# Will this change to a Trainium2 kernel pass its check?

The kernel runs 3 model parts in a row (mamba780, stable3, mt5d) on the 8 cores of one Trainium2 chip. It is written with Tile and Bass and kept as a source tree under src/, which a build step joins into one file. The check builds it, runs it in the instruction-level simulator with the race detector on, and compares the outputs with a reference. The source before the change passes.

## The change

~~~diff
--- a/src/common/exchange.py
+++ b/src/common/exchange.py
@@ -1,7 +1,7 @@
 ALL = [list(range(8))]
-def gather(kit, every, mine, pattern):
-    with kit.tc.collective(replica_groups=ALL, shared_outs=[every], sems=1) as link:
-        came = link.sems[0]
-        due = link.remote_dma_broadcast_einops(every, mine, remote_sem=came, repeat=pattern)
-        link.wait_inc(came, due.remote_sem_inc() if hasattr(due, "remote_sem_inc") else due, acquire=[every])
+def gather(kit, *sends):
+    with kit.tc.collective(replica_groups=ALL, shared_outs=[every for every, _, _ in sends], sems=len(sends)) as link:
+        due = [link.remote_dma_broadcast_einops(every, mine, remote_sem=came, repeat=how) for came, (every, mine, how) in zip(link.sems, sends)]
+        for came, inc, (every, _, _) in zip(link.sems, due, sends):
+            link.wait_inc(came, inc, acquire=[every])
 
--- a/src/mamba780/intake.py
+++ b/src/mamba780/intake.py
@@ -10,17 +10,17 @@
     m["x"] = kit.stream.fetch("m.x", [128, D], ins["mamba780_x"][:, :], BF16)
     m["w_z"] = kit.stream.fetch("m.w_z", [128, KD, MINE], rows("w_z"), BF16)
     m["w_pg"] = kit.stream.fetch("m.w_pg", [128, KD, 256], rows("w_u")[:, :, 3072:], BF16)
+    m["g_a"] = small(kit, "g_a", KD, 0, BF16)
+    nc.scalar.dma_start(out=m["g_a"][:], in_=ins["mamba780_g_a"][:].rearrange("(p k) -> p k", k=KD))
+    m["w_dt"] = kit.sbuf("m.w_dt", [128, KD, H], BF16)
+    nc.scalar.dma_start(out=m["w_dt"][:], in_=rows("w_dt"))
+    m["row"] = kit.sbuf("m.row", [1, 2 * H], BF16)
+    for i, name in enumerate(("dt_bias", "a_log")):
+        nc.scalar.dma_start(out=m["row"][:, H * i : H * i + H], in_=ins["mamba780_" + name][:].rearrange("(one h) -> one h", one=1))
     act_pid = nc.scalar.partition_id()
     m["taps_rows"] = kit.sbuf("m.taps", [TAPS, 640], BF16)
     nc.scalar.dma_start(out=m["taps_rows"][:, :MINE], in_=ins["mamba780_taps"][:, ds(act_pid * MINE, MINE)])
     nc.scalar.dma_start(out=m["taps_rows"][:, MINE:], in_=ins["mamba780_taps"][:, 3072:])
-    m["w_dt"] = kit.sbuf("m.w_dt", [128, KD, H], BF16)
-    nc.scalar.dma_start(out=m["w_dt"][:], in_=rows("w_dt"))
-    m["g_a"] = small(kit, "g_a", KD, 0, BF16)
-    nc.scalar.dma_start(out=m["g_a"][:], in_=ins["mamba780_g_a"][:].rearrange("(p k) -> p k", k=KD))
-    m["row"] = kit.sbuf("m.row", [1, 2 * H], BF16)
-    for i, name in enumerate(("dt_bias", "a_log")):
-        nc.scalar.dma_start(out=m["row"][:, H * i : H * i + H], in_=ins["mamba780_" + name][:].rearrange("(one h) -> one h", one=1))
     m["skip"] = kit.sbuf("m.skip", [2, 3], BF16)
     nc.scalar.dma_start(out=m["skip"][:], in_=ins["mamba780_skip"][:].rearrange("(i two) -> two i", two=2))
     m["g_rows"] = kit.sbuf("m.g_rows", [3, 128], BF16)
@@ -48,8 +48,10 @@
     for i in (3, 4, 0, 1, 2):
         for j in range(TAPS):
             tap = columns[:, TAPS * i + j : TAPS * i + j + 1]
-            engine = nc.vector if i >= 3 else nc.gpsimd
-            engine.tensor_scalar(out=m["taps"][:, i, j, :], in0=ident[:], scalar1=tap, scalar2=None, op0=ALU.mult)
+            if i >= 3:
+                nc.vector.tensor_scalar(out=m["taps"][:, i, j, :], in0=ident[:], scalar1=tap, scalar2=None, op0=ALU.mult)
+            else:
+                nc.scalar.activation(out=m["taps"][:, i, j, :], in_=ident[:], func=ACT.Copy, scale=tap)
     m["u"] = kit.sbuf("m.u", [128, 5, TAPS - 1 + 128], BF16)
     nc.vector.memset(m["u"][:, :, : TAPS - 1], 0.0)
 def scalars(kit, m):
--- a/src/mamba780/out.py
+++ b/src/mamba780/out.py
@@ -19,9 +19,9 @@
     return step
 def gather_mix(kit, m):
     m["all"] = kit.sbuf("m.all", [128, 8, 386], BF16)
-    gather(kit, m["all"][:], m["pay"][:], "R p c -> S p R c")
+    gather(kit, (m["all"][:], m["pay"][:], "R p c -> S p R c"))
 def gather_y(kit, m, y0):
-    gather(kit, y0.rearrange("p (r c) -> p r c", r=8), m["y"][:], "R p c -> S p R c")
+    gather(kit, (y0.rearrange("p (r c) -> p r c", r=8), m["y"][:], "R p c -> S p R c"))
 def store(kit, y0):
     kit.nc.sync.dma_start(out=kit.outs[0][:, :], in_=y0)
 
--- a/src/mamba780/plan.py
+++ b/src/mamba780/plan.py
@@ -1,24 +1,25 @@
 from src.common.plan import ACTS, KT0, KT1, V2
+_B = KT1 + 9216
 SBUF = {
     "m.w_pg": (KT0, 6144),
     "m.w_val": (KT0 + 6144, 9216),
     "m.w_z": (KT0 + 15360, 9216),
-    "m.x": (KT1, 3072),
-    "m.xn": (KT1 + 3072, 3072),
-    "m.hT": (KT1 + 6144, 3072),
-    "m.tanh": (KT1 + 9216, 1536),
-    "m.tanh2": (KT1 + 10752, 1536),
-    "m.u2": (KT1 + 12288, 1280),
-    "m.gate2": (KT1 + 13568, 1536),
-    "m.vdt": (KT1 + 15104, 768),
-    "m.w_dt": (KT1 + 15872, 160),
-    "m.taps": (KT1 + 16032, 1280),
-    "m.u": (KT1 + 17312, 1312),
-    "m.diags": (KT1 + 18624, 5120),
-    "m.skips": (KT1 + 23744, 768),
-    "m.g_rows": (KT1 + 24512, 256),
-    "m.row": (KT1 + 24768, 32),
-    "m.skip": (KT1 + 24800, 32),
+    "m.diags": (KT0 + 24576, 5120),
+    "m.tanh": (KT0 + 29696, 1536),
+    "m.tanh2": (KT0 + 31232, 1536),
+    "m.u2": (KT1, 1280),
+    "m.gate2": (KT1 + 1280, 1536),
+    "m.vdt": (KT1 + 2816, 768),
+    "m.w_dt": (KT1 + 3584, 160),
+    "m.taps": (KT1 + 3744, 1280),
+    "m.u": (KT1 + 5024, 1312),
+    "m.skips": (KT1 + 6336, 768),
+    "m.g_rows": (KT1 + 7104, 256),
+    "m.row": (KT1 + 7360, 32),
+    "m.skip": (KT1 + 7392, 32),
+    "m.x": (_B, 3072),
+    "m.xn": (_B + 3072, 3072),
+    "m.hT": (_B + 6144, 3072),
     "m.w_o": (V2, 9216),
     "m.fade": (V2 + 9216, 3072),
     "m.link": (V2 + 12288, 1536),
--- a/src/mt5d/config.py
+++ b/src/mt5d/config.py
@@ -3,10 +3,11 @@
 H = HEADS // PAIRS
 MINE = H * E
 HID = FFN // CORES
+OUT = D // CORES
 KD = D // 128
 RT = SRC // 128
 EPS = 1e-6
 SCALE = 0.125
 FOUR, EIGHT = ("core_a", "core_b"), ("core_a", "core_b", "hbm")
-SHARDS = {f"mt5d_w_{n}": (None, FOUR) for n in ("q", "k", "v", "cq", "ck", "cv")} | {f"mt5d_w_{n}": (None, EIGHT) for n in ("gate", "up")}
+SHARDS = {f"mt5d_w_{n}": (None, FOUR) for n in ("q", "k", "v", "cq", "ck", "cv")} | {f"mt5d_w_{n}": (None, EIGHT) for n in ("gate", "up", "down")}
 
--- a/src/mt5d/ffn.py
+++ b/src/mt5d/ffn.py
@@ -2,13 +2,14 @@
 from src.common.matmul import over_k
 from src.common.pointwise import gelu2
 from src.common.types import ALU, BF16, F32
-from src.mt5d.config import HID, KD, D, T
+from src.mt5d.config import HID, KD, OUT, D, T
 from src.mt5d.stream import HALF, halves
-def hidden(kit, d):
-    nc = kit.nc
-    ps = kit.bank(1, "d_gu", [128, 4, T])
+def project(kit, d):
+    ps = d["gu"] = kit.bank(1, "d_gu", [128, 4, T])
     for i in range(4):
         over_k(kit, ps[:, i, :], [d["w_gu"][:, k, 128 * i : 128 * i + 128] for k in range(KD)], [d["hT"][:, k, :] for k in range(KD)])
+def hidden(kit, d):
+    nc, ps = kit.nc, d["gu"]
     g0, g1, g2, g3 = (kit.sbuf(f"d.g{i}", [128, 2, T], F32) for i in range(4))
     roots = d["R"][:].unsqueeze(1).to_broadcast([128, 2, T])
     nc.vector.tensor_tensor(out=g0[:], in0=ps[:, :2, :], in1=roots, op=ALU.mult)
@@ -18,13 +19,20 @@
     nc.vector.scalar_tensor_tensor(out=d["hid"][:], in0=g3[:], scalar=0.5, in1=g1[:], op0=ALU.mult, op1=ALU.mult)
 def send_hidden(kit, d):
     d["every"] = kit.sbuf("d.all", [128, 8, 2 * T], BF16)
-    gather(kit, d["every"][:], d["hid"][:].rearrange("p i t -> p (i t)"), "R p c -> S p R c")
+    gather(kit, (d["every"][:], d["hid"][:].rearrange("p i t -> p (i t)"), "R p c -> S p R c"))
+def down(kit, d):
+    every = d["every"]
+    ps = kit.bank(1, "d_down", [T, OUT])
+    over_k(kit, ps[:], [every[:, k // 2, T * (k % 2) : T * (k % 2) + T] for k in range(16)], [d["w_down"][:, k, :] for k in range(16)])
+    mine = kit.sbuf("d.down", [T, OUT], BF16)
+    kit.nc.vector.tensor_copy(mine[:], ps[:])
+    d["downs"] = kit.sbuf("d.downs", [T, 8, OUT], BF16)
+    gather(kit, (d["downs"][:], mine[:], "R p c -> S p R c"))
 def finish(kit, d):
-    nc, every = kit.nc, d["every"]
-    y = kit.sbuf("d.y", [T, D], BF16)
+    nc = kit.nc
+    y, downs = kit.sbuf("d.y", [T, D], BF16), d["downs"][:].rearrange("p r c -> p (r c)")
     for half, out in enumerate(halves(d)):
         cols = slice(HALF * half, HALF * half + HALF)
-        over_k(kit, out, [every[:, k // 2, T * (k % 2) : T * (k % 2) + T] for k in range(16)], [d["w_down"][k // 8][:, k % 8, cols] for k in range(16)], first=False)
-        (nc.scalar.copy if half else nc.vector.tensor_copy)(y[:, cols], out)
+        nc.vector.tensor_tensor(out=y[:, cols], in0=out, in1=downs[:, cols], op=ALU.add)
         nc.sync.dma_start(out=kit.outs[2][:, cols], in_=y[:, cols])
 
--- a/src/mt5d/loads.py
+++ b/src/mt5d/loads.py
@@ -1,6 +1,6 @@
 from src.common.matmul import transposes
 from src.common.types import BF16
-from src.mt5d.config import HID, KD, MINE, PAIRS, RT, D
+from src.mt5d.config import HID, KD, MINE, OUT, PAIRS, RT, D
 GAINS = ("g_a", "g_c", "g_m")
 def gains(kit, d):
     d["gain_rows"] = kit.sbuf("d.gain_rows", [3, D], BF16)
@@ -28,7 +28,7 @@
     w = kit.sbuf("d.w_gu", [128, KD, 2 * HID], BF16)
     rows = [kit.ins["mt5d_w_" + name][:, :].rearrange("(p k) n -> p k n", k=KD) for name in ("gate", "up")]
     d["w_gu"] = kit.stream.load(w, *((w[:, :, HID * i : HID * i + HID], rows[i]) for i in range(2)))
-def down(kit, d, half):
-    w = kit.ins["mt5d_w_down"][:, :].rearrange("(k p) n -> p k n", p=128)[:, 8 * half : 8 * half + 8, :]
-    d["w_down"][half] = kit.stream.fetch(f"d.w_down{half}", [128, 8, D], w, BF16)
+def down(kit, d):
+    w = kit.ins["mt5d_w_down"][:, :].rearrange("(k p) n -> p k n", p=128)
+    d["w_down"] = kit.stream.fetch("d.w_down", [128, 16, OUT], w, BF16)
 
--- a/src/mt5d/plan.py
+++ b/src/mt5d/plan.py
@@ -14,8 +14,9 @@
     "d.w_co": (KT2 + 12288, 12288),
     "d.kmT": (KT2 + 24576, 3840),
     "d.vm": (KT2 + 28416, 1920),
-    "d.w_down0": (V0, 12288),
-    "d.w_down1": (V0 + 12288, 12288),
+    "d.w_down": (V0, 3072),
+    "d.down": (V0 + 3072, 192),
+    "d.downs": (V0 + 3264, 1536),
         "d.xn": (WIN + 3072, 1536),
     "d.hT": (WIN + 4608, 1152),
     "d.qT": (WIN + 5760, 576),
--- a/src/mt5d/stream.py
+++ b/src/mt5d/stream.py
@@ -20,7 +20,7 @@
     for k0, k1 in ((0, 3), (3, KD)):
         scale = d[gain][:, k0:k1].unsqueeze(2).to_broadcast([128, k1 - k0, T])
         nc.vector.tensor_tensor(out=d["hT"][:, k0:k1, :], in0=flat[:, k0:k1, :T], in1=scale, op=ALU.mult)
-def roots(kit, d, parts, spread=True):
+def roots(kit, d, parts):
     nc = kit.nc
     ms, rs = small(kit, "ms", 2, 96)[:T, :], small(kit, "rs", 1, 128)[:T, :]
     junk = kit.sbuf("d.junk", [T, HALF], BF16)
@@ -29,11 +29,11 @@
     nc.gpsimd.tensor_scalar(out=rs, in0=ms[:, 0:1], scalar1=ms[:, 1:2], scalar2=EPS, op0=ALU.add, op1=ALU.add)
     nc.gpsimd.tensor_tensor(out=rs, in0=rs, in1=kit.consts.minus_half[:T, :], op=ALU.pow)
     d["rs"] = rs
-    if spread:
-        ps = kit.bank(5, "d_roots", [128, T])
-        d["R"] = kit.sbuf("d.R", [128, T], F32)
-        nc.tensor.matmul(ps[:], lhsT=rs.to_broadcast([T, 128]), rhs=kit.consts.ident32[:T, :T], start=True, stop=True)
-        nc.scalar.copy(d["R"][:], ps[:])
+def roots_row(kit, d):
+    ps = kit.bank(5, "d_roots", [128, T])
+    d["R"] = kit.sbuf("d.R", [128, T], F32)
+    kit.nc.tensor.matmul(ps[:], lhsT=d["rs"].to_broadcast([T, 128]), rhs=kit.consts.ident32[:T, :T], start=True, stop=True)
+    kit.nc.scalar.copy(d["R"][:], ps[:])
 def copied(kit, d):
     x = kit.sbuf("d.xn", [T, D], BF16)
     for i, part in enumerate(halves(d)):
@@ -59,9 +59,9 @@
     kit.nc.gpsimd.memset(d["mixT"][64:, 1, :], 0.0)
     kit.nc.vector.tensor_copy(d["mixT"][:, 0, :], out[:, 0, :])
     kit.nc.scalar.copy(d["mixT"][:64, 1, :], out[:64, 1, :])
-def send_heads(kit, d, place):
+def send_heads(kit, d, place, *more):
     d["every"] = kit.sbuf(place, [128, 8, 2 * T], BF16)
-    gather(kit, d["every"][:], d["mixT"][:].rearrange("p s t -> p (s t)"), "R p c -> S p R c")
+    gather(kit, (d["every"][:], d["mixT"][:].rearrange("p s t -> p (s t)"), "R p c -> S p R c"), *more)
 def add_heads(kit, d, w):
     every = d["every"]
     left = [every[:, 2 * i, :T] for i in range(PAIRS)] + [every[:64, 2 * i, T:] for i in range(PAIRS)]
--- a/src/schedule.py
+++ b/src/schedule.py
@@ -1,62 +1,70 @@
 from src.common.consts import late_consts
+from src.common.exchange import gather
 from src.common.matmul import warm_bank
 from src.common.types import BF16, ORDERED
 from src.mamba780 import decay, intake, mix, out, project
 from src.mt5d import cross, ffn, loads as mt5d_loads, memory, selfattn, stream
 from src.stable3 import keys, loads, norm, out as stable_out, qkv, scores, values
 WIDE = (4, 5, 6, 7)
-def start(kit, m, s):
+def start(kit, m):
     m.update(intake.load(kit))
     intake.load_out(kit, m)
-    loads.pieces(kit, s, "k", 0, 8)
-    for name in "qkv":
-        loads.projection(kit, s, name)
 def mamba780(kit, m, s, d, y0):
+    qkv.window(kit, s, 0)
     warm_bank(kit, 2, 12)
     intake.normed(kit, m)
+    qkv.window(kit, s, 1)
     intake.steps_row(kit, m)
     intake.taps(kit, m)
     loads.vectors(kit, s)
     mt5d_loads.gains(kit, d)
+    warm_bank(kit, 6, 4)
     project.steps(kit, m)
     decay.steps(kit, m)
+    project.channels(kit, m, project.LINKS, 2)
     project.gates(kit, m)
-    project.channels(kit, m, project.LINKS, 2)
+    project.tapped(kit, m, project.LINKS, 2)
     decay.decays(kit, m)
+    project.gated(kit, m)
+    decay.fades(kit, m)
     project.channels(kit, m, project.VALUES, 3)
-    project.tapped(kit, m, project.LINKS, 2)
-    decay.fades(kit, m)
-    project.gated(kit, m)
+    loads.pieces(kit, s, "k", 0, 4)
     intake.scalars(kit, m)
     decay.links(kit, m)
     project.tapped(kit, m, project.VALUES, 3)
     decay.values(kit, m)
     mix.mixed(kit, m)
     out.gather_mix(kit, m)
+    qkv.window(kit, s, 2)
     late_consts(kit)
-    keys.units(kit, s, 0, 16, banks=WIDE)
-    out.output(kit, m)
+    keys.units(kit, s, 0, 10, banks=WIDE)
+    step = out.output(kit, m)
+    kit.stream.hold(step)
+    loads.pieces(kit, s, "k", 4, 8)
+    for name in "qkv":
+        loads.projection(kit, s, name)
     out.gather_y(kit, m, y0)
     norm.scalars(kit, s)
     mt5d_loads.gain_columns(kit, d)
-    keys.units(kit, s, 16, 32, banks=WIDE)
+    keys.units(kit, s, 10, 24, banks=WIDE)
 def stable3(kit, s, d, y0):
     norm.normed(kit, s, y0)
-    qkv.windows(kit, s)
     loads.pieces(kit, s, "k", 8, 12)
-    loads.pieces(kit, s, "v", 0, 4)
     norm.residual(kit, s, y0)
     qkv.project(kit, s, "q")
     qkv.turned(kit, s, "q")
+    keys.units(kit, s, 24, 28, "s")
     qkv.project(kit, s, "k")
     qkv.queries(kit, s)
     qkv.turned(kit, s, "k")
+    keys.units(kit, s, 28, 32, "s")
     qkv.project(kit, s, "v")
     qkv.fresh(kit, s)
+    loads.pieces(kit, s, "v", 0, 8)
     attention(kit, s, d, y0)
-    warm_bank(kit, 4, 12)
+    warm_bank(kit, 4, 14)
     step = stable_out.output(kit, s, 0)
-    stable_out.gather_y(kit, s, 0)
+    gather(kit, stable_out.send_y(kit, s, 0))
     kit.stream.hold(step)
     mt5d_loads.heads(kit, d, "q", "k", "v")
     stable_out.output(kit, s, 1)
@@ -64,7 +72,6 @@
     for name in ("S", "G", "P", "pn", "dg"):
         s[name] = {}
     s["mixT"] = kit.sbuf("s.mixT", [80, 4, 96], BF16)
-    loads.pieces(kit, s, "v", 4, 8)
     scores.scores(kit, s, 0)
     keys.units(kit, s, 32, 36, banks=(0, 1, 6, 7))
     scores.softmax(kit, s, 0)
@@ -91,29 +98,27 @@
     mt5d_loads.outward(kit, d, "o")
     mt5d_loads.memory(kit, d)
     mt5d_loads.heads(kit, d, "ck", "cv")
-    stream.begin(kit, d, y1)
     stream.roots(kit, d, [y1[:, :384], y1[:, 384:]])
     warm_bank(kit, 4, 2)
     selfattn.project(kit, d)
-    warm_bank(kit, 5, 2)
+    stream.roots_row(kit, d)
+    stream.begin(kit, d, y1)
     selfattn.scores(kit, d)
     warm_bank(kit, 1, 12)
     selfattn.softmax(kit, d)
     selfattn.mixed(kit, d)
-    stream.send_heads(kit, d, "d.all")
+    stream.send_heads(kit, d, "d.all", stable_out.send_y(kit, s, 1))
     memory.transposed(kit, d)
     memory.keys(kit, d, 0)
-    memory.keys(kit, d, 1)
     step = stream.add_heads(kit, d, d["w_o"])
     kit.stream.hold(step)
     mt5d_loads.heads(kit, d, "cq")
     mt5d_loads.outward(kit, d, "co")
     mt5d_loads.hidden(kit, d)
-    mt5d_loads.down(kit, d, 0)
-    stable_out.gather_y(kit, s, 1)
-    warm_bank(kit, 2, 3)
+    mt5d_loads.down(kit, d)
+    memory.keys(kit, d, 1)
     stream.turned(kit, d, stream.copied(kit, d), "g_c")
-    stream.roots(kit, d, stream.halves(d), spread=False)
+    stream.roots(kit, d, stream.halves(d))
     for r in range(2):
         memory.values(kit, d, r)
     cross.queries(kit, d)
@@ -121,24 +126,25 @@
         memory.values(kit, d, r)
     cross.attend(kit, d)
     stream.send_heads(kit, d, "d.all2")
-    warm_bank(kit, 2, 18)
-    step = stream.add_heads(kit, d, d["w_co"])
-    kit.stream.hold(step)
-    mt5d_loads.down(kit, d, 1)
+    warm_bank(kit, 2, 14)
+    stream.add_heads(kit, d, d["w_co"])
     stable_out.store(kit, s, 0)
     stable_out.store(kit, s, 1)
     warm_bank(kit, 2, 4)
     stream.turned(kit, d, stream.copied(kit, d), "g_m")
     stream.roots(kit, d, stream.halves(d))
     warm_bank(kit, 3, 2)
+    ffn.project(kit, d)
+    stream.roots_row(kit, d)
     ffn.hidden(kit, d)
     ffn.send_hidden(kit, d)
-    warm_bank(kit, 2, 28)
+    warm_bank(kit, 2, 24)
+    ffn.down(kit, d)
     ffn.finish(kit, d)
 def run(kit):
-    m, s, d = {}, {"raw_k": {}, "raw_v": {}, "kT": {}, "ps": {}}, {"w_down": {}}
+    m, s, d = {}, {"raw_k": {}, "raw_v": {}, "kT": {}, "ps": {}, "win": {}}, {"w_down": {}}
     with kit.tc.manual_schedule(engines=ORDERED):
-        start(kit, m, s)
+        start(kit, m)
         y0 = kit.sbuf("s.y0", [128, 2560], BF16)
         mamba780(kit, m, s, d, y0[:, :1536])
         stable3(kit, s, d, y0)
--- a/src/stable3/out.py
+++ b/src/stable3/out.py
@@ -4,7 +4,7 @@
 from src.stable3.config import NEXT, REST, B, E, H
 def gather_mix(kit, s):
     s["all"] = kit.sbuf("s.all", [E, 8, H, B], BF16)
-    gather(kit, s["all"][:].rearrange("e r h b -> e r (h b)"), s["mixT"][:].rearrange("e h b -> e (h b)"), "R p c -> S p R c")
+    gather(kit, (s["all"][:].rearrange("e r h b -> e r (h b)"), s["mixT"][:].rearrange("e h b -> e (h b)"), "R p c -> S p R c"))
 def output(kit, s, part):
     w, width, at = ((s["w_next"], NEXT, 0), (s["w_rest"], REST, NEXT))[part]
     every = s["all"]
@@ -13,10 +13,9 @@
     y = s[f"y{part}"] = kit.sbuf(f"s.y{part}_", [B, width], BF16)
     kit.nc.vector.tensor_tensor(out=y[:], in0=ps[:], in1=s["res"][:, at : at + width], op=ALU.add)
     return last
-def gather_y(kit, s, part):
-    width = (NEXT, REST)[part]
-    s[f"every{part}"] = kit.sbuf(f"s.every{part}", [B, 8, width], BF16)
-    gather(kit, s[f"every{part}"][:], s[f"y{part}"][:], "R p c -> S p R c")
+def send_y(kit, s, part):
+    s[f"every{part}"] = kit.sbuf(f"s.every{part}", [B, 8, (NEXT, REST)[part]], BF16)
+    return s[f"every{part}"][:], s[f"y{part}"][:], "R p c -> S p R c"
 def store(kit, s, part):
     lo, width = ((0, NEXT), (8 * NEXT, REST))[part]
     kit.nc.sync.dma_start(out=kit.outs[1][:, lo : lo + 8 * width], in_=s[f"every{part}"][:].rearrange("p r c -> p (r c)"))
--- a/src/stable3/plan.py
+++ b/src/stable3/plan.py
@@ -9,7 +9,7 @@
     "s.w_k": (KT2 + 12800, 12800),
     "s.xn": (KT2 + 25600, 3072),
     "s.hT": (KT2 + 28672, 3840),
-    **{f"s.k{i}": (WIN + PIECE * i, PIECE) for i in range(4)},
+    **{f"s.k{i}": (KT1 + 12288 + PIECE * i, PIECE) for i in range(4)},
     **{f"s.k{4 + i}": (V0 + PIECE * i, PIECE) for i in range(4)},
     **{f"s.k{8 + i}": (V2 + PIECE * i, PIECE) for i in range(4)},
     "s.w_v": (V1, 12800),
--- a/src/stable3/qkv.py
+++ b/src/stable3/qkv.py
@@ -1,10 +1,9 @@
 from src.common.matmul import over_k, transposes
 from src.common.types import ALU, BF16, F32
 from src.stable3.config import BLOCKS, KD, MINE, PER, TURN, B, E, H
-def windows(kit, s):
-    s["win"] = [kit.sbuf(f"s.win{i}", [128, 129, 32], BF16) for i in range(BLOCKS)]
-    for win in s["win"]:
-        kit.nc.gpsimd.memset(win[:], 0.0)
+def window(kit, s, i):
+    s["win"][i] = kit.sbuf(f"s.win{i}", [128, 129, 32], BF16)
+    kit.nc.vector.memset(s["win"][i][:], 0.0)
 def project(kit, s, name):
     ps = s["ps"][name] = kit.bank(2 + "qkv".index(name), f"{name}_ps", [B, H, E])
     over_k(kit, ps[:].rearrange("b h e -> b (h e)"), [s["hT"][:, k, :] for k in range(KD)], [s["w_" + name][:, k, :] for k in range(KD)])
~~~

## Review

The diff moves tiles in src/mamba780/plan.py and s.k0 to s.k3 in src/stable3/plan.py, using the base names KT0 and KT1. Which offsets do these names have, and which tiles does every plan place on them?

~~~text
$ grep -rnE 'KT0|KT1|KT2|WIN|\bV0|\bV1|\bV2|ACTS|PIECE' src
src/stable3/plan.py:1:from src.common.plan import ACTS, CONST, KT0, KT1, KT2, V0, V1, V2, WIN
src/stable3/plan.py:2:PIECE = 5120
src/stable3/plan.py:3:_A = ACTS + 6880
src/stable3/plan.py:5:    "s.kT0": (KT0, 32768),
src/stable3/plan.py:6:    "s.kT1": (KT1, 32768),
src/stable3/plan.py:7:    "s.kT2": (KT2, 32768),
src/stable3/plan.py:8:    "s.w_q": (KT2, 12800),
src/stable3/plan.py:9:    "s.w_k": (KT2 + 12800, 12800),
src/stable3/plan.py:10:    "s.xn": (KT2 + 25600, 3072),
src/stable3/plan.py:11:    "s.hT": (KT2 + 28672, 3840),
src/stable3/plan.py:12:    **{f"s.k{i}": (WIN + PIECE * i, PIECE) for i in range(4)},
src/stable3/plan.py:13:    **{f"s.k{4 + i}": (V0 + PIECE * i, PIECE) for i in range(4)},
src/stable3/plan.py:14:    **{f"s.k{8 + i}": (V2 + PIECE * i, PIECE) for i in range(4)},
src/stable3/plan.py:15:    "s.w_v": (V1, 12800),
src/stable3/plan.py:16:    **{f"s.win{i}": (WIN + 8256 * i, 8256) for i in range(3)},
src/stable3/plan.py:17:    **{f"s.v{4 * i + q}": (at + PIECE * q, PIECE) for i, at in enumerate((V0, V1, V2)) for q in range(4)},
src/stable3/plan.py:18:    "s.w_next": (KT0, 6144),
src/stable3/plan.py:19:    "s.w_rest": (KT0 + 6144, 14336),
src/stable3/plan.py:20:    "s.all": (ACTS, 6144),
src/mamba780/plan.py:1:from src.common.plan import ACTS, KT0, KT1, V2
src/mamba780/plan.py:3:    "m.w_pg": (KT0, 6144),
src/mamba780/plan.py:4:    "m.w_val": (KT0 + 6144, 9216),
src/mamba780/plan.py:5:    "m.w_z": (KT0 + 15360, 9216),
src/mamba780/plan.py:6:    "m.x": (KT1, 3072),
src/mamba780/plan.py:7:    "m.xn": (KT1 + 3072, 3072),
src/mamba780/plan.py:8:    "m.hT": (KT1 + 6144, 3072),
src/mamba780/plan.py:9:    "m.tanh": (KT1 + 9216, 1536),
src/mamba780/plan.py:10:    "m.tanh2": (KT1 + 10752, 1536),
src/mamba780/plan.py:11:    "m.u2": (KT1 + 12288, 1280),
src/mamba780/plan.py:12:    "m.gate2": (KT1 + 13568, 1536),
src/mamba780/plan.py:13:    "m.vdt": (KT1 + 15104, 768),
src/mamba780/plan.py:14:    "m.w_dt": (KT1 + 15872, 160),
src/mamba780/plan.py:15:    "m.taps": (KT1 + 16032, 1280),
src/mamba780/plan.py:16:    "m.u": (KT1 + 17312, 1312),
src/mamba780/plan.py:17:    "m.diags": (KT1 + 18624, 5120),
src/mamba780/plan.py:18:    "m.skips": (KT1 + 23744, 768),
src/mamba780/plan.py:19:    "m.g_rows": (KT1 + 24512, 256),
src/mamba780/plan.py:20:    "m.row": (KT1 + 24768, 32),
src/mamba780/plan.py:21:    "m.skip": (KT1 + 24800, 32),
src/mamba780/plan.py:22:    "m.w_o": (V2, 9216),
(85 lines in all)
~~~

The search gave relative places but not the base values: s.k0 to s.k3 would move to KT1 + 12288, inside the 32768 bytes of s.kT1. From that result and the kit.sbuf calls of the diff: where are the bases set, and where are kit.sbuf and its release rules defined?

~~~text
$ grep -rnE '^(KT|WIN|V[0-9]|ACTS|CONST|ORDERED|[A-Z0-9, ]+ =)|def (sbuf|bank|fetch|load|hold|small|pieces|units|piece)|raw_k|kT\b|kT"|win"' src
src/stable3/norm.py:5:def small(kit, name, width, at, dtype=F32):
src/stable3/config.py:1:B, D, HEADS, E, PAST = 96, 2560, 32, 80, 128
src/stable3/config.py:2:CORES = 8
src/stable3/config.py:3:H = HEADS // CORES
src/stable3/config.py:4:MINE = H * E
src/stable3/config.py:5:KD = D // 128
src/stable3/config.py:6:STEPS, CHUNKS = 16, 8
src/stable3/config.py:7:GROUPS, EACH = 8, 2
src/stable3/config.py:8:RUN = 4
src/stable3/config.py:9:BLOCKS, PER = 3, 32
src/stable3/config.py:10:EPS = 1e-6
src/stable3/config.py:11:SCALE = 0.111803399
src/stable3/config.py:12:TURN = 10
src/stable3/config.py:13:ROWS = 32
src/stable3/config.py:14:NEXT, REST = 96, 224
src/stable3/config.py:15:EIGHT = ("core_a", "core_b", "hbm")
src/stable3/config.py:16:SHARDS = {f"stable3_w_{n}": (None, EIGHT) for n in "qkv"} | {f"stable3_{n}_past": (None, EIGHT, None, None) for n in "kv"}
src/stable3/values.py:10:    slots = s["win"][i][:].rearrange("p n w -> p (n w)")
src/stable3/values.py:23:    win = s["win"][i][:].rearrange("p n w -> p (n w)")
src/stable3/plan.py:2:PIECE = 5120
src/stable3/plan.py:4:SBUF = {
src/stable3/scores.py:7:    win = s["win"][i][:E].rearrange("e n w -> e (n w)")
src/stable3/scores.py:12:            keys = s["kT"][i][:, b // 4, :, lane : lane + CHUNKS]
src/stable3/scores.py:15:    nc.tensor.matmul(gram[:], lhsT=s["win"][i][:E, :128, 0], rhs=s["knT"][:, i, :, :].rearrange("e h b -> e (h b)"), start=True, stop=True)
src/stable3/scores.py:37:    nc.vector.memset(s["win"][i][:E, :128, 0], 0.0)
src/stable3/loads.py:14:def piece(kit, s, name, n):
src/stable3/loads.py:17:def pieces(kit, s, name, first, last):
src/stable3/qkv.py:5:    s["win"] = [kit.sbuf(f"s.win{i}", [128, 129, 32], BF16) for i in range(BLOCKS)]
src/stable3/qkv.py:6:    for win in s["win"]:
src/stable3/qkv.py:26:        out, part = s["win"][i][:E, :128, 0].rearrange("e (h b) -> e h b", h=H), qT[:, :, PER * i : PER * i + PER]
src/stable3/qkv.py:31:    kT = kit.bank(1, "kn_t", [E, H, B], BF16)
src/stable3/qkv.py:32:    transposes(kit, kT[:, :, :], [s["k"][:, h, :] for h in range(H)], ident)
src/stable3/qkv.py:33:    nc.vector.tensor_copy(s["knT"][:].rearrange("e i h b -> e h i b"), kT[:].rearrange("e h (i b) -> e h i b", i=BLOCKS))
src/stable3/keys.py:9:        s["kT"][block] = kit.sbuf(f"s.kT{block}", [E, GROUPS, STEPS, 128], BF16)
src/stable3/keys.py:10:    raw = s["raw_k"][group // EACH][:, group % EACH, :]
src/stable3/keys.py:14:    out = s["kT"][block][:, group % GROUPS, 8 * half : 8 * half + 8, :]
src/stable3/keys.py:16:def units(kit, s, first, last, engines="vsvsv", banks=(6, 7)):
src/mamba780/intake.py:5:def small(kit, name, width, at, dtype=F32):
src/mamba780/intake.py:7:def load(kit):
src/mamba780/intake.py:31:def load_out(kit, m):
(104 lines in all)
~~~

The result did not show the bases or kit.sbuf, but src/stable3/keys.py:9 takes s.kT blocks and line 10 reads s.raw_k by group. When is s.kT1 taken, relative to the reads of s.k0 to s.k3 that would now lie inside it?

~~~text
$ cat -n src/stable3/keys.py | sed -n '1,30p'
1	from src.common.matmul import transposes, warm
2	from src.common.types import BF16, F32
3	from src.stable3.config import EACH, GROUPS, STEPS, E
4	def unit(kit, s, n, engine, bank):
5	    nc = kit.nc
6	    group, half = n // 2, n % 2
7	    block = group // GROUPS
8	    if n % (2 * GROUPS) == 0:
9	        s["kT"][block] = kit.sbuf(f"s.kT{block}", [E, GROUPS, STEPS, 128], BF16)
10	    raw = s["raw_k"][group // EACH][:, group % EACH, :]
11	    flat = kit.bank(bank, f"k_t{n}", [E, 8, 128], BF16)
12	    warm(kit, flat[:, :2, :].bitcast(F32))
13	    transposes(kit, flat[:, :, :], [raw[:, E * j : E * j + E] for j in range(8 * half, 8 * half + 8)], kit.consts.ident)
14	    out = s["kT"][block][:, group % GROUPS, 8 * half : 8 * half + 8, :]
15	    (nc.vector.tensor_copy if engine == "v" else nc.scalar.copy)(out, flat[:])
16	def units(kit, s, first, last, engines="vsvsv", banks=(6, 7)):
17	    for n in range(first, last):
18	        unit(kit, s, n, engines[n % len(engines)], banks[n % len(banks)])
~~~

That the bases are not yet printed stands open; src/stable3/plan.py:1 imports KT0, KT1, WIN and the rest from src/common/plan.py. Which values do they have there, and how is the pool laid out?

~~~text
$ cat -n src/common/plan.py | sed -n '1,60p'
1	CONST, KT0, KT1, KT2 = 0, 4096, 36864, 69632
2	WIN, V0, V1, V2, ACTS, END = 102400, 127168, 147648, 168128, 188608, 212800
3	SBUF = {
4	    "ident": (0, 256),
5	    "ident32": (256, 512),
6	    "upper": (768, 512),
7	    "late": (1280, 512),
8	    "causal": (1792, 384),
9	    "mask4": (2176, 32),
10	    "ones": (2208, 32),
11	    "minus_half": (2240, 32),
12	    "mask16": (2272, 64),
13	    "fours": (2336, 64),
14	    "ones_row": (2400, 256),
15	    "halves": (2656, 256),
16	}
~~~

In keys.py unit n reads piece n // 4 and s.kT1 begins at unit 16, after the reads of pieces 0 to 3; plan.py gives KT1 = 36864. It is open how a tile and stream wait. Where do the functions of kit.stream and kit.sbuf stand, and who calls hold and fetch?

~~~text
$ grep -rnE 'def |stream\.|^class |SBUF|\.release|tile_release|wait_|sems' src/common
src/common/kit.py:4:class Kit:
src/common/kit.py:5:    def __init__(self, tc, ins, outs, stack, plans):
src/common/kit.py:10:    def sbuf(self, name, shape, dtype, part=0):
src/common/kit.py:12:    def bank(self, number, name, shape, *dtype):
src/common/arena.py:4:SBUF_BYTES = 212_800
src/common/arena.py:5:class Arena:
src/common/arena.py:6:    def __init__(self, tc, stack, *plans):
src/common/arena.py:11:                assert at % 32 == 0 and at + size <= SBUF_BYTES, (name, at, size)
src/common/arena.py:15:    def sbuf(self, name, shape, dtype, part=0):
src/common/arena.py:20:    def bank(self, number, name, shape, dtype=F32):
src/common/stream.py:3:class Stream:
src/common/stream.py:4:    def __init__(self, kit):
src/common/stream.py:9:    def hold(self, step):
src/common/stream.py:11:    def load(self, tile, *pieces):
src/common/stream.py:21:    def fetch(self, name, shape, in_, dtype):
src/common/order.py:3:def after(kit, later, earlier, reason):
src/common/pointwise.py:2:def silu2(kit, out, x, tmp):
src/common/pointwise.py:5:def softplus(kit, out, x, tmp):
src/common/pointwise.py:11:def gelu2(kit, out, x, tmp, tmp2):
src/common/consts.py:3:class Consts:
src/common/consts.py:4:    def __init__(self, kit):
src/common/consts.py:34:def late_consts(kit):
src/common/plan.py:3:SBUF = {
src/common/matmul.py:1:def over_k(kit, out, left, right, first=True, last=True):
src/common/matmul.py:7:def transposes(kit, out, blocks, ident):
src/common/matmul.py:12:def warm(kit, out, times=1):
src/common/matmul.py:17:def warm_bank(kit, bank, times):
src/common/exchange.py:2:def gather(kit, every, mine, pattern):
src/common/exchange.py:3:    with kit.tc.collective(replica_groups=ALL, shared_outs=[every], sems=1) as link:
src/common/exchange.py:4:        came = link.sems[0]
src/common/exchange.py:6:        link.wait_inc(came, due.remote_sem_inc() if hasattr(due, "remote_sem_inc") else due, acquire=[every])
src/common/norms.py:2:def mean_square(kit, row, junk, out, width):
src/common/norms.py:4:def mean_square_dve(kit, row, junk, out, width):
src/common/norms.py:6:def inverse_root(kit, out, mean, eps):
src/common/norms.py:9:def scaled(kit, out, row, scale):
src/common/norms.py:11:def centred(kit, out, row, mean, scale):
~~~

The first grep was cut and shows src/mamba780/plan.py only through m.w_o; intake.py in the diff moves the transfers and taps. Which of the mamba tiles on the new places does intake.py write and read, and by which queue and engine?

~~~text
$ cat -n src/mamba780/intake.py | sed -n '1,80p'
1	from src.common import norms
2	from src.common.matmul import transposes
3	from src.common.types import ACT, ALU, BF16, F32, ds
4	from src.mamba780.config import EPS, H, KD, MINE, OUT, TAPS, D
5	def small(kit, name, width, at, dtype=F32):
6	    return kit.sbuf("m.small", [128, width], dtype, part=at)
7	def load(kit):
8	    nc, ins, m = kit.nc, kit.ins, {}
9	    rows = lambda name: ins["mamba780_" + name][:, :].rearrange("(p k) n -> p k n", k=KD)
10	    m["x"] = kit.stream.fetch("m.x", [128, D], ins["mamba780_x"][:, :], BF16)
11	    m["w_z"] = kit.stream.fetch("m.w_z", [128, KD, MINE], rows("w_z"), BF16)
12	    m["w_pg"] = kit.stream.fetch("m.w_pg", [128, KD, 256], rows("w_u")[:, :, 3072:], BF16)
13	    act_pid = nc.scalar.partition_id()
14	    m["taps_rows"] = kit.sbuf("m.taps", [TAPS, 640], BF16)
15	    nc.scalar.dma_start(out=m["taps_rows"][:, :MINE], in_=ins["mamba780_taps"][:, ds(act_pid * MINE, MINE)])
16	    nc.scalar.dma_start(out=m["taps_rows"][:, MINE:], in_=ins["mamba780_taps"][:, 3072:])
17	    m["w_dt"] = kit.sbuf("m.w_dt", [128, KD, H], BF16)
18	    nc.scalar.dma_start(out=m["w_dt"][:], in_=rows("w_dt"))
19	    m["g_a"] = small(kit, "g_a", KD, 0, BF16)
20	    nc.scalar.dma_start(out=m["g_a"][:], in_=ins["mamba780_g_a"][:].rearrange("(p k) -> p k", k=KD))
21	    m["row"] = kit.sbuf("m.row", [1, 2 * H], BF16)
22	    for i, name in enumerate(("dt_bias", "a_log")):
23	        nc.scalar.dma_start(out=m["row"][:, H * i : H * i + H], in_=ins["mamba780_" + name][:].rearrange("(one h) -> one h", one=1))
24	    m["skip"] = kit.sbuf("m.skip", [2, 3], BF16)
25	    nc.scalar.dma_start(out=m["skip"][:], in_=ins["mamba780_skip"][:].rearrange("(i two) -> two i", two=2))
26	    m["g_rows"] = kit.sbuf("m.g_rows", [3, 128], BF16)
27	    nc.scalar.dma_start(out=m["g_rows"][:], in_=ins["mamba780_g_o"][:].rearrange("(i p) -> i p", p=128))
28	    pid = kit.pid = nc.sync.partition_id()
29	    m["w_val"] = kit.stream.fetch("m.w_val", [128, KD, MINE], rows("w_u")[:, :, ds(pid * MINE, MINE)], BF16)
30	    return m
31	def load_out(kit, m):
32	    m["w_o"] = kit.stream.fetch("m.w_o", [128, 24, OUT], kit.ins["mamba780_w_o"][:, :].rearrange("(k p) n -> p k n", p=128), BF16)
33	    m["xres"] = kit.stream.fetch("m.xres", [128, OUT], kit.ins["mamba780_x"][:, ds(kit.pid * OUT, OUT)], BF16)
34	def steps_row(kit, m):
35	    nc = kit.nc
36	    wide = kit.bank(5, "row_ps", [128, 2 * H])
37	    nc.tensor.matmul(wide[:], lhsT=kit.consts.ones_row[:], rhs=m["row"][:], start=True, stop=True)
38	    m["bias"], m["rate"] = small(kit, "bias", H, 32), small(kit, "rate", H, 256)
39	    nc.vector.tensor_copy(m["bias"][:], wide[:, :H])
40	    nc.scalar.activation(out=m["rate"][:], in_=wide[:, H:], func=ACT.Exp)
41	def taps(kit, m):
42	    nc, ident = kit.nc, kit.consts.ident
43	    flat = kit.bank(4, "taps_t", [128, 5, TAPS], BF16)
44	    transposes(kit, flat[:, :, :], [m["taps_rows"][:, 128 * i : 128 * i + 128] for i in range(5)], ident)
45	    columns = small(kit, "taps", 5 * TAPS, 160)
46	    nc.vector.tensor_copy(columns[:], flat[:].rearrange("p i j -> p (i j)"))
47	    m["taps"] = kit.sbuf("m.diags", [128, 5, TAPS, 128], BF16)
48	    for i in (3, 4, 0, 1, 2):
49	        for j in range(TAPS):
50	            tap = columns[:, TAPS * i + j : TAPS * i + j + 1]
51	            engine = nc.vector if i >= 3 else nc.gpsimd
52	            engine.tensor_scalar(out=m["taps"][:, i, j, :], in0=ident[:], scalar1=tap, scalar2=None, op0=ALU.mult)
53	    m["u"] = kit.sbuf("m.u", [128, 5, TAPS - 1 + 128], BF16)
54	    nc.vector.memset(m["u"][:, :, : TAPS - 1], 0.0)
55	def scalars(kit, m):
56	    nc, ident = kit.nc, kit.consts.ident
57	    flat = kit.bank(5, "gain_t", [128, 1, 4], BF16)
58	    transposes(kit, flat[:, :, :], [m["g_rows"][:, :]], ident)
59	    m["gain_o"] = small(kit, "gain_o", 3, 288)
60	    nc.vector.tensor_copy(m["gain_o"][:], flat[:, 0, :3])
61	    wide = kit.bank(4, "skip_ps", [128, 3])
62	    nc.tensor.matmul(wide[:], lhsT=kit.consts.halves[:], rhs=m["skip"][:], start=True, stop=True)
63	    skip = small(kit, "skip", 3, 96)
64	    nc.vector.tensor_copy(skip[:], wide[:])
65	    m["skips"] = kit.sbuf("m.skips", [128, 3, 128], BF16)
66	    for i in range(3):
67	        nc.vector.tensor_scalar(out=m["skips"][:, i, :], in0=ident[:], scalar1=skip[:, i : i + 1], scalar2=0.25, op0=ALU.mult, op1=ALU.mult)
68	def normed(kit, m):
69	    nc = kit.nc
70	    ms, rs = small(kit, "ms", 1, 352), small(kit, "rs", 1, 384)
71	    xn = kit.sbuf("m.xn", [128, D], BF16)
72	    norms.mean_square_dve(kit, m["x"][:], xn[:], ms[:], D)
73	    norms.inverse_root(kit, rs[:], ms[:], EPS)
74	    norms.scaled(kit, xn[:], m["x"][:], rs[:])
75	    m["hT"] = kit.sbuf("m.hT", [128, KD, 128], BF16)
76	    cols = xn[:].rearrange("t (p k) -> t k p", k=KD)
77	    for half in range(2):
78	        k0 = 6 * half
79	        flat = kit.bank(half, f"x_t{half}", [128, 6, 128], BF16)
80	        transposes(kit, flat[:, :, :], [cols[:, k0 + i, :] for i in range(6)], kit.consts.ident)
~~~

The result showed intake.py's loads and, at lines 51-52, the old VectorE and GpSimdE writers of m.diags (the diff moves the GpSimdE ones to ScalarE), but no release rule. The grep listed src/common/arena.py:15 for sbuf. How does the arena place a tile on bytes that an earlier tile held, and when does it release that one?

~~~text
$ cat -n src/common/arena.py | sed -n '1,40p'
1	from math import prod
2	from src.common.types import F32, PSUM, SIZE
3	BANK = 2048
4	SBUF_BYTES = 212_800
5	class Arena:
6	    def __init__(self, tc, stack, *plans):
7	        self.plan = {}
8	        for plan in plans:
9	            for name, (at, size) in plan.items():
10	                assert name not in self.plan, name
11	                assert at % 32 == 0 and at + size <= SBUF_BYTES, (name, at, size)
12	                self.plan[name] = (at, size)
13	        self.bytes = stack.enter_context(tc.tile_pool(name="arena", bufs=1))
14	        self.banks = stack.enter_context(tc.tile_pool(name="banks", bufs=1, space=PSUM))
15	    def sbuf(self, name, shape, dtype, part=0):
16	        at, size = self.plan[name]
17	        need = prod(shape[1:]) * SIZE[dtype]
18	        assert part + need <= size, (name, part, need, size)
19	        return self.bytes.tile(list(shape), dtype, name=name.replace(".", "_"), offset=at + part)
20	    def bank(self, number, name, shape, dtype=F32):
21	        assert prod(shape[1:]) * SIZE[dtype] <= BANK * (8 - number), (name, shape)
22	        return self.banks.tile(list(shape), dtype, name=name, offset=number * BANK)
~~~

The grep also listed src/common/stream.py:9-21 for hold, load and fetch, which the diff calls in a new order. Which engine and queues carry the transfers, and what does hold bind?

~~~text
$ cat -n src/common/stream.py | sed -n '1,40p'
1	from src.common.order import after
2	RING = 10
3	class Stream:
4	    def __init__(self, kit):
5	        self.kit = kit
6	        self.ring = [kit.tc.alloc_semaphore(f"stream{i}") for i in range(RING)]
7	        self.started = 0
8	        self.held_by = None
9	    def hold(self, step):
10	        self.held_by = step
11	    def load(self, tile, *pieces):
12	        sem = self.ring[self.started % RING]
13	        self.started += 1
14	        with self.kit.tc.tile_critical(name=f"load{self.started}", done={(sem, 16 * len(pieces)): [tile[:]]}) as section:
15	            if self.held_by is not None:
16	                after(self.kit, section, self.held_by.ins, "the stream pauses for an exchange")
17	                self.held_by = None
18	            for out, in_ in pieces:
19	                self.kit.nc.sync.dma_start(out=out, in_=in_).then_inc(sem, 16)
20	        return tile
21	    def fetch(self, name, shape, in_, dtype):
22	        tile = self.kit.sbuf(name, shape, dtype)
23	        return self.load(tile, (tile[:], in_))
~~~

Units 0 to 9 take s.kT0 over m.diags, m.tanh and m.tanh2 (KT0 + 24576 onward), before out.output and after mix. Where in src/mamba780 are the tiles taps, tanh, x, xn, hT, w_z, w_val, gate and u2 last used?

~~~text
$ grep -rnE '^def |m\["(taps|tanh|tanh2|x|xn|hT|w_z|w_pg|w_val|gate|gate2|u2|u|z|vdt|skips|w_dt)"\]|m\.tanh|m\.u2|m\.gate|m\.vdt|m\.all' src/mamba780
src/mamba780/mix.py:3:def mixed(kit, m):
src/mamba780/mix.py:7:        nc.tensor.matmul(out[:, i, :], lhsT=m["skips"][:, i, :], rhs=m["u2"][:, i, :], start=i == 0, stop=False)
src/mamba780/mix.py:10:        nc.tensor.matmul(out[low : low + 64, h // 2, :], lhsT=m["vdt"][:, h, :], rhs=m["link"][:, h, :], start=False, stop=h >= H - 2)
src/mamba780/mix.py:12:    nc.vector.tensor_tensor(out=mix[:], in0=out[:], in1=m["gate2"][:], op=ALU.mult)
src/mamba780/intake.py:5:def small(kit, name, width, at, dtype=F32):
src/mamba780/intake.py:7:def load(kit):
src/mamba780/intake.py:10:    m["x"] = kit.stream.fetch("m.x", [128, D], ins["mamba780_x"][:, :], BF16)
src/mamba780/intake.py:11:    m["w_z"] = kit.stream.fetch("m.w_z", [128, KD, MINE], rows("w_z"), BF16)
src/mamba780/intake.py:12:    m["w_pg"] = kit.stream.fetch("m.w_pg", [128, KD, 256], rows("w_u")[:, :, 3072:], BF16)
src/mamba780/intake.py:17:    m["w_dt"] = kit.sbuf("m.w_dt", [128, KD, H], BF16)
src/mamba780/intake.py:18:    nc.scalar.dma_start(out=m["w_dt"][:], in_=rows("w_dt"))
src/mamba780/intake.py:29:    m["w_val"] = kit.stream.fetch("m.w_val", [128, KD, MINE], rows("w_u")[:, :, ds(pid * MINE, MINE)], BF16)
src/mamba780/intake.py:31:def load_out(kit, m):
src/mamba780/intake.py:34:def steps_row(kit, m):
src/mamba780/intake.py:41:def taps(kit, m):
src/mamba780/intake.py:47:    m["taps"] = kit.sbuf("m.diags", [128, 5, TAPS, 128], BF16)
src/mamba780/intake.py:52:            engine.tensor_scalar(out=m["taps"][:, i, j, :], in0=ident[:], scalar1=tap, scalar2=None, op0=ALU.mult)
src/mamba780/intake.py:53:    m["u"] = kit.sbuf("m.u", [128, 5, TAPS - 1 + 128], BF16)
src/mamba780/intake.py:54:    nc.vector.memset(m["u"][:, :, : TAPS - 1], 0.0)
src/mamba780/intake.py:55:def scalars(kit, m):
src/mamba780/intake.py:65:    m["skips"] = kit.sbuf("m.skips", [128, 3, 128], BF16)
src/mamba780/intake.py:67:        nc.vector.tensor_scalar(out=m["skips"][:, i, :], in0=ident[:], scalar1=skip[:, i : i + 1], scalar2=0.25, op0=ALU.mult, op1=ALU.mult)
src/mamba780/intake.py:68:def normed(kit, m):
src/mamba780/intake.py:72:    norms.mean_square_dve(kit, m["x"][:], xn[:], ms[:], D)
src/mamba780/intake.py:74:    norms.scaled(kit, xn[:], m["x"][:], rs[:])
src/mamba780/intake.py:75:    m["hT"] = kit.sbuf("m.hT", [128, KD, 128], BF16)
src/mamba780/intake.py:82:        nc.vector.tensor_tensor(out=m["hT"][:, k0 : k0 + 6, :], in0=flat[:], in1=gain, op=ALU.mult)
src/mamba780/decay.py:7:def steps(kit, m):
src/mamba780/decay.py:14:def decays(kit, m):
src/mamba780/decay.py:27:def fades(kit, m):
src/mamba780/decay.py:34:def links(kit, m):
src/mamba780/decay.py:37:    nc.tensor.matmul(base[:], lhsT=m["u2"][:, PUT, :], rhs=m["u2"][:, GET, :], start=True, stop=True)
src/mamba780/decay.py:40:def values(kit, m):
src/mamba780/decay.py:44:        nc.tensor.transpose(flat[:, i, :], m["u2"][:, i, :], kit.consts.ident[:])
src/mamba780/decay.py:45:    m["vdt"] = kit.sbuf("m.vdt", [128, H, 64], BF16)
src/mamba780/decay.py:47:        out=m["vdt"][:], in0=flat[:].rearrange("p i (h e) -> p (i h) e", h=2), scalar=0.0625,
src/mamba780/project.py:7:def steps(kit, m):
src/mamba780/project.py:9:    over_k(kit, m["dt_ps"][:], [m["hT"][:, k, :] for k in range(KD)], [m["w_dt"][:, k, :] for k in range(KD)])
src/mamba780/project.py:10:def channels(kit, m, tiles, bank):
src/mamba780/project.py:13:        w, lo = (m["w_pg"], 128 * at) if i >= PUT else (m["w_val"], 128 * i)
(64 lines in all)
~~~

Every listed use of m.hT, m.xn, m.vdt and m.gate2 in src/mamba780 precedes unit 16. The list was cut before m.tanh and most of project.py. Where do the remaining s. and m. tiles lie, among them s.every1, s.y1 and the m. tiles on ACTS, now that window 2 and send_y come earlier?

~~~text
$ grep -rnE '^    +(\*\*\{f)?"[sm]\.[A-Za-z0-9_{}]+": \((ACTS|_[A-Z]|V2 \+|CONST|WIN|[A-Z]+_)|^_[A-Z] =|^def .*(send|begin|halves|add_heads)|kit\.bank\([0-9]' src
src/stable3/norm.py:9:    flat = kit.bank(5, "affine_t", [128, RUN, 2 * KD // RUN], BF16)
src/stable3/norm.py:14:    turn = kit.bank(4, "turn_ps", [128, 2, TURN])
src/stable3/values.py:5:    wide = kit.bank(5, f"spread_ps{i}", [128, STEPS, GROUPS])
src/stable3/plan.py:3:_A = ACTS + 6880
src/stable3/plan.py:12:    **{f"s.k{i}": (WIN + PIECE * i, PIECE) for i in range(4)},
src/stable3/plan.py:16:    **{f"s.win{i}": (WIN + 8256 * i, 8256) for i in range(3)},
src/stable3/plan.py:20:    "s.all": (ACTS, 6144),
src/stable3/plan.py:21:    "s.y0": (_A, 5120),
src/stable3/plan.py:22:    "s.every1": (_A, 3584),
src/stable3/plan.py:23:    "s.q": (_A + 5120, 640),
src/stable3/plan.py:24:    "s.k": (_A + 5760, 640),
src/stable3/plan.py:25:    "s.v": (_A + 6400, 640),
src/stable3/plan.py:26:    "s.knT": (_A + 7040, 768),
src/stable3/plan.py:27:    "s.vn": (_A + 7808, 480),
src/stable3/plan.py:28:    "s.turn": (_A + 8288, 768),
src/stable3/plan.py:29:    "s.raw": (_A + 9056, 512),
src/stable3/plan.py:30:    "s.p": (_A + 9568, 1024),
src/stable3/plan.py:31:    **{f"s.diag{i}": (CONST + 2912 + 256 * i, 256) for i in range(3)},
src/stable3/plan.py:32:    "s.o": (_A + 10848, 160),
src/stable3/plan.py:33:    "s.mixT": (_A + 11008, 768),
src/stable3/plan.py:34:    "s.res": (_A + 11776, 640),
src/stable3/plan.py:35:    "s.y0_": (_A + 12416, 192),
src/stable3/plan.py:36:    "s.y1_": (_A + 12608, 448),
src/stable3/plan.py:37:    "s.every0": (_A + 13056, 1536),
src/stable3/plan.py:38:    "s.rows": (_A + 14592, 1024),
src/stable3/plan.py:39:    "s.turn_row": (_A + 15616, 64),
src/stable3/plan.py:40:    "s.small": (_A + 15680, 768),
src/stable3/scores.py:6:    out = s["S"][i] = kit.bank(2 + i % 2, f"s_ps{i}", [128, STEPS, CHUNKS])
src/stable3/scores.py:14:    gram = s["G"][i] = kit.bank(4, f"gram_ps{i}", [128, 128])
src/stable3/qkv.py:9:    ps = s["ps"][name] = kit.bank(2 + "qkv".index(name), f"{name}_ps", [B, H, E])
src/stable3/qkv.py:23:    qT = kit.bank(0, "q_t", [E, H, B], BF16)
src/stable3/qkv.py:31:    kT = kit.bank(1, "kn_t", [E, H, B], BF16)
src/stable3/qkv.py:36:    vn = kit.bank(5, "vn_ps", [128, BLOCKS, E])
src/stable3/out.py:11:    ps = kit.bank(2 + part, f"y1_ps{part}", [B, width])
src/mamba780/mix.py:5:    out = kit.bank(1, "mix_ps", [128, 3, 128])
src/mamba780/mix.py:15:    total = kit.bank(0, "ss_ps", [128, 1])
src/mamba780/intake.py:36:    wide = kit.bank(5, "row_ps", [128, 2 * H])
src/mamba780/intake.py:43:    flat = kit.bank(4, "taps_t", [128, 5, TAPS], BF16)
src/mamba780/intake.py:57:    flat = kit.bank(5, "gain_t", [128, 1, 4], BF16)
src/mamba780/intake.py:61:    wide = kit.bank(4, "skip_ps", [128, 3])
(76 lines in all)
~~~

The mt5d plan in the diff shows d.w_down, d.down and d.downs at V0. Which bytes do the other d. tiles take, among them d.gain_rows, and do they meet s.win2, s.y1 or s.every1?

~~~text
$ cat -n src/mt5d/plan.py | sed -n '1,60p'
1	from src.common.plan import ACTS, CONST, KT0, KT1, KT2, V0, WIN
2	_A = ACTS + 23328
3	SBUF = {
4	    "d.mem": (KT0 + 20480, 7680),
5	    "d.memT": (KT1, 7680),
6	    "d.w_ck": (KT1 + 7680, 2304),
7	    "d.w_cv": (KT1 + 9984, 2304),
8	    "d.w_q": (KT1 + 12288, 2304),
9	    "d.w_k": (KT1 + 14592, 2304),
10	    "d.w_v": (KT1 + 16896, 2304),
11	    "d.w_cq": (KT1 + 19200, 2304),
12	    "d.w_gu": (KT1 + 21504, 6144),
13	    "d.w_o": (KT2, 12288),
14	    "d.w_co": (KT2 + 12288, 12288),
15	    "d.kmT": (KT2 + 24576, 3840),
16	    "d.vm": (KT2 + 28416, 1920),
17	    "d.w_down0": (V0, 12288),
18	    "d.w_down1": (V0 + 12288, 12288),
19	        "d.xn": (WIN + 3072, 1536),
20	    "d.hT": (WIN + 4608, 1152),
21	    "d.qT": (WIN + 5760, 576),
22	    "d.kT": (WIN + 6336, 576),
23	    "d.v": (WIN + 6912, 384),
24	    "d.s": (WIN + 7296, 1152),
25	    "d.p": (WIN + 8448, 3840),
26	    "d.pT": (WIN + 12288, 2880),
27	    "d.mixT": (WIN + 15168, 384),
28	    "d.hid": (WIN + 15552, 384),
29	    "d.y": (WIN + 15936, 1536),
30	    **{f"d.g{i}": (WIN + 17472 + 768 * i, 768) for i in range(4)},
31	    "d.junk": (WIN + 20544, 768),
32	    "d.R": (WIN + 21312, 384),
33	    "d.all": (ACTS, 3072),
34	    "d.all2": (ACTS + 3072, 3072),
35	    "d.small": (_A, 512),
36	    "d.gain_rows": (ACTS + 19936, 1536),
37	}
~~~

The printed plans show that s.y1_ ends at _A + 13056, s.every1 lies on s.y0, d.gain_rows (ACTS + 19936) does not meet the windows. The PSUM banks of mt5d were cut. Which banks and d.small parts do stream, selfattn, memory and ffn take around roots_row (bank 5), the later begin and d_down (bank 1)?

~~~text
$ grep -rnE 'kit\.bank\(|small\(kit|^def |first=|last=|d\["(R|rs)"\]' src/mt5d
src/mt5d/selfattn.py:5:def project(kit, d):
src/mt5d/selfattn.py:13:    v_ps = d["v_ps"] = kit.bank(3, "d_v", [T, MINE])
src/mt5d/selfattn.py:15:def scores(kit, d):
src/mt5d/selfattn.py:17:    split(kit, d["kT"], d["k_ps"], d["R"])
src/mt5d/selfattn.py:19:    nc.scalar.activation(out=d["v"][:], in_=d["v_ps"][:], func=ACT.Copy, scale=d["rs"])
src/mt5d/selfattn.py:20:    s_ps = d["s_ps"] = kit.bank(4, "d_s", [T, H, T])
src/mt5d/selfattn.py:23:def softmax(kit, d):
src/mt5d/selfattn.py:26:    top, total = small(kit, "top", H, 160)[:T, :], small(kit, "total", H, 192)[:T, :]
src/mt5d/selfattn.py:28:        out=s[:], in0=d["s_ps"][:], scalar=d["rs"], in1=kit.consts.causal[:].unsqueeze(1).to_broadcast([T, H, T]), op0=ALU.mult, op1=ALU.add
src/mt5d/selfattn.py:37:def mixed(kit, d):
src/mt5d/selfattn.py:39:    flat = kit.bank(5, "d_p_t", [T, H, T], BF16)
src/mt5d/selfattn.py:43:    out = kit.bank(1, "d_mix", [128, 2, T])
src/mt5d/cross.py:6:def queries(kit, d):
src/mt5d/cross.py:9:def scores(kit, d, h):
src/mt5d/cross.py:10:    s = d["cs"][h] = kit.bank(2 + 2 * (h % 2), f"d_cs{h}", [T, SRC])
src/mt5d/cross.py:13:def tops(kit, d, h):
src/mt5d/cross.py:15:    var = d["var"][h] = small(kit, f"cross{h}", 4, 224 + 32 * h)[:T, :]
src/mt5d/cross.py:18:def exponents(kit, d, h):
src/mt5d/cross.py:22:def weights(kit, d, h):
src/mt5d/cross.py:26:    flat = kit.bank(0, f"d_cp_t{h}", [128, RT, 128], BF16)
src/mt5d/cross.py:32:def attend(kit, d):
src/mt5d/cross.py:34:    d["rs8"] = small(kit, "rs8", 1, 320)[:T, :]
src/mt5d/cross.py:35:    kit.nc.vector.tensor_single_scalar(out=d["rs8"], in_=d["rs"], scalar=SCALE, op=ALU.mult)
src/mt5d/cross.py:42:    d["cmix"] = kit.bank(1, "d_cmix", [128, 2, T])
src/mt5d/stream.py:6:def small(kit, name, width, at, dtype=F32):
src/mt5d/stream.py:8:def begin(kit, d, x):
src/mt5d/stream.py:9:    d["x"] = kit.bank(6, "d_stream", [T, 2, 512])[:, :, :HALF]
src/mt5d/stream.py:12:def halves(d, cols=None):
src/mt5d/stream.py:14:def turned(kit, d, x, gain):
src/mt5d/stream.py:17:    flat = kit.bank(0, "d_x_t", [128, KD, 128], BF16)
src/mt5d/stream.py:23:def roots(kit, d, parts, spread=True):
src/mt5d/stream.py:25:    ms, rs = small(kit, "ms", 2, 96)[:T, :], small(kit, "rs", 1, 128)[:T, :]
src/mt5d/stream.py:31:    d["rs"] = rs
src/mt5d/stream.py:33:        ps = kit.bank(5, "d_roots", [128, T])
src/mt5d/stream.py:34:        d["R"] = kit.sbuf("d.R", [128, T], F32)
src/mt5d/stream.py:36:        nc.scalar.copy(d["R"][:], ps[:])
src/mt5d/stream.py:37:def copied(kit, d):
src/mt5d/stream.py:42:def head_rows(h):
src/mt5d/stream.py:44:def across(kit, bank, w, right, width):
src/mt5d/stream.py:45:    ps = kit.bank(bank, f"across{bank}", [128, 2, width])
(65 lines in all)
~~~

d_roots and d_p_t start at bank 5, d_v at bank 3, d_s at bank 4, d_stream at bank 6, and d_cs at banks 2 and 4; the banks of memory were cut, and the helper split and across were not opened. Does the check on the changed kernel agree that no released tile is read?

## Verdict

1. The change moves mamba tiles, puts s.k0 to s.k3 at KT1 + 12288, takes windows earlier, joins two sends in a gather, delays R and begin, and shards w_down.
2. s.k0 starts on the new m.xn and reaches into m.hT. m.x ends at KT1 + 9216 + 3072 = KT1 + 12288, so it stays clear. The pieces are fetched after channels(VALUES) in the new schedule; arena.py:19 requests each tile at a fixed offset.
3. s.k3 ends at KT1 + 12288 + 4 * 5120 = KT1 + 32768, exactly KT2. keys.py:7-10 takes s.kT1 at unit 16, while units 0 to 15 read pieces 0 to 3. This risk weighs most and comes out ordered.
4. Window 2 spans WIN + 16512 to WIN + 24768, exactly V0. The pieces have left WIN; d.gain_rows is at ACTS + 19936.
5. s.every1 lies on s.y0; s.y1_ is separate; its gather moves earlier, into the one of send_heads.
6. d.down starts at V0 + 3072 and d.downs at V0 + 3264; the sizes 3072, 192 and 1536 do not overlap. The k // 2, k % 2 indexing is unchanged.
7. Bank 5 for R is apart from d_v (bank 3) and d_stream (from bank 6). Copy with a tile scale already appears at selfattn.py:19.
8. Open: the library's rule for releases, reuse of a stream semaphore after 10 loads, removal of hasattr in gather, the last use of m.tanh, and the banks in split and across. They are likely harmless.

Forecast: passes.

## The check

~~~text
tile_stack_mamba780_stable3_mt5d.py: 37 modules, 1250 lines
Relative error of output 0 in the simulator: 3.911e-03
Relative error of output 1 in the simulator: 4.921e-03
Relative error of output 2 in the simulator: 7.563e-03
1 passed
~~~

## What the pass rests on

The check passed, with errors of 3.911e-03, 4.921e-03 and 7.563e-03. The candidate is the place of the k pieces behind project.channels for VALUES, as s.k0 covers m.xn and part of m.hT. What does the library say about the release of a tile when an overlapping tile is requested before its last use?

~~~text
$ grep -rnE '[Rr]eleas.*(overlap|tile|slot)|overlap.*(offset|tile)|waiting for tile slot|potentially conflicting' docs
(library or docs, not printed)
~~~

The schedule of the changed tree has to be copied exactly for a patch. Which lines stand around project.channels for VALUES, loads.pieces and the windows in src/schedule.py?

~~~text
$ cat -n src/schedule.py | sed -n '9,66p'
9	def start(kit, m):
10	    m.update(intake.load(kit))
11	    intake.load_out(kit, m)
12	def mamba780(kit, m, s, d, y0):
13	    qkv.window(kit, s, 0)
14	    warm_bank(kit, 2, 12)
15	    intake.normed(kit, m)
16	    qkv.window(kit, s, 1)
17	    intake.steps_row(kit, m)
18	    intake.taps(kit, m)
19	    loads.vectors(kit, s)
20	    mt5d_loads.gains(kit, d)
21	    warm_bank(kit, 6, 4)
22	    project.steps(kit, m)
23	    decay.steps(kit, m)
24	    project.channels(kit, m, project.LINKS, 2)
25	    project.gates(kit, m)
26	    project.tapped(kit, m, project.LINKS, 2)
27	    decay.decays(kit, m)
28	    project.gated(kit, m)
29	    decay.fades(kit, m)
30	    project.channels(kit, m, project.VALUES, 3)
31	    loads.pieces(kit, s, "k", 0, 4)
32	    intake.scalars(kit, m)
33	    decay.links(kit, m)
34	    project.tapped(kit, m, project.VALUES, 3)
35	    decay.values(kit, m)
36	    mix.mixed(kit, m)
37	    out.gather_mix(kit, m)
38	    qkv.window(kit, s, 2)
39	    late_consts(kit)
40	    keys.units(kit, s, 0, 10, banks=WIDE)
41	    step = out.output(kit, m)
42	    kit.stream.hold(step)
43	    loads.pieces(kit, s, "k", 4, 8)
44	    for name in "qkv":
45	        loads.projection(kit, s, name)
46	    out.gather_y(kit, m, y0)
47	    norm.scalars(kit, s)
48	    mt5d_loads.gain_columns(kit, d)
49	    keys.units(kit, s, 10, 24, banks=WIDE)
50	def stable3(kit, s, d, y0):
51	    norm.normed(kit, s, y0)
52	    loads.pieces(kit, s, "k", 8, 12)
53	    norm.residual(kit, s, y0)
54	    qkv.project(kit, s, "q")
55	    qkv.turned(kit, s, "q")
56	    keys.units(kit, s, 24, 28, "s")
57	    qkv.project(kit, s, "k")
58	    qkv.queries(kit, s)
59	    qkv.turned(kit, s, "k")
60	    keys.units(kit, s, 28, 32, "s")
61	    qkv.project(kit, s, "v")
62	    qkv.fresh(kit, s)
63	    loads.pieces(kit, s, "v", 0, 8)
64	    attention(kit, s, d, y0)
65	    warm_bank(kit, 4, 14)
66	    step = stable_out.output(kit, s, 0)
~~~

In src/schedule.py lines 30 and 31 set the order. The docs search pointed to docs/trainium-docs/programming-models/02-tile.md:48, on tiles placed by hand, where a first write waits for earlier overlapping tiles. How does that page treat an old tile used again after that write?

~~~text
$ cat -n docs/trainium-docs/programming-models/02-tile.md | sed -n '46,66p'
(library or docs, not printed)
~~~

The page showed that, for tiles placed by hand with offset=, a tile's first write waits for the last use of the tiles that were written before it on its bytes, so a fetch of the pieces placed behind m.hT's last use is likely harmless. Does loading s.k0 to s.k3 before intake.normed, ahead of the first writes of m.xn and m.hT, make the waits circular?

The place of loads.pieces for k 0 to 4 after intake.normed guards the bytes from KT1 + 12288, shared by s.k0, m.xn and m.hT. If the pieces come first, the first write of m.xn must wait until keys.units has read s.k0. The transposes that read s.k0 stand after mix.mixed in the TensorE program, while the transposes of m.xn stand ahead of them. Tile's scheduler should find that m.xn waits for s.k0 and s.k0 is released only by work behind m.xn, a cycle.

~~~diff
--- a/src/schedule.py
+++ b/src/schedule.py
@@ -12,6 +12,7 @@
 def mamba780(kit, m, s, d, y0):
     qkv.window(kit, s, 0)
     warm_bank(kit, 2, 12)
+    loads.pieces(kit, s, "k", 0, 4)
     intake.normed(kit, m)
     qkv.window(kit, s, 1)
     intake.steps_row(kit, m)
@@ -28,7 +29,6 @@
     project.gated(kit, m)
     decay.fades(kit, m)
     project.channels(kit, m, project.VALUES, 3)
-    loads.pieces(kit, s, "k", 0, 4)
     intake.scalars(kit, m)
     decay.links(kit, m)
     project.tapped(kit, m, project.VALUES, 3)
~~~

Deadlock at the build: Tile's scheduler likely reports m_xn waiting for the slot held by s_k0, before any core runs.

~~~text
tile_stack_mamba780_stable3_mt5d.py: 37 modules, 1250 lines
E   concourse.bass_interp.DeadlockException: Deadlock detected!
E   Tile m_xn_220 (needed by I-221, InstTensorScalarPtr from src/common/norms.py:5) is waiting for a slot of tag 'offset=49152 bytes=3072 bufs=1 align_bytes=32' of pool 'arena' (bufs=1); live tiles on the bytes of that tag's free slots: s_k0_198.
E   If tiles on the same bytes must be live at the same time, give one of them other bytes, for example with offset= or a larger ring window.
Core 0 deadlocked waiting for tile slot m_xn_220 (space=SB, bytes=393216, tag=Some("offset=49152 bytes=3072 bufs=1 align_bytes=32_arena_95")) in I-221
(cores stuck: [0]; every core's waits and its program are in check.log)
1 failed
~~~

## Why

The change puts m.xn (src/mamba780/plan.py) and s.k0 (src/stable3/plan.py) both at byte 49152, KT1 + 12288. By 02-tile.md, a tile placed by hand with offset= gets its first write only after the last use of every tile written before it on the same bytes. The version that passed fetches s.k0 after intake.normed, behind project.channels for VALUES. With the fetch ahead of intake.normed, Tile's scheduler stopped the build: m_xn_220 waited for bytes held by s_k0_198, whose reads in keys.units stood behind intake.normed. The runs do not isolate other places of the fetch, the windows, the two-send gather or the sharded w_down. Fetching s.k0 before m.xn was written failed on shared bytes; separate bytes, as before the change, held, and so did the later fetch on shared bytes.

Read before the verdict: src/stable3/keys.py:1-30, src/common/plan.py:1-60, src/mamba780/intake.py:1-80, src/common/arena.py:1-40, src/common/stream.py:1-40, src/mt5d/plan.py:1-60.
